# Will this change to a Trainium2 kernel pass its check?

The kernel runs 3 model parts in a row (loftr, wavlm, wan) on the 8 cores of one Trainium2 chip. It is written with Tile and Bass and kept as a source tree under src/, which a build step joins into one file. The check builds it, runs it in the instruction-level simulator with the race detector on, and compares the outputs with a reference. The source before the change passes.

## The change

~~~diff
--- a/src/schedule.py
+++ b/src/schedule.py
@@ -60,11 +60,12 @@
     window(x, w)
     loftr.rows_out(h, k, l)
     wan.keep_warm(h, k, 16)
-    with s.block(h, "stream_raw", gate=w["w_vn"]):
+    with s.block(h, "stream_raw", gate=w["w_vn"], small=[s.late]):
         wavlm_loads.loads(s, w, ins, ("o",))
         wan_loads.mod_columns(h, s, n, ins, 0)
         wavlm_loads.ffn_loads(s, w, ins)
         wan_loads.slot_columns(h, s, n, ins)
+        wan_loads.late_small(h, s.late, nc.sync, n, ins)
     wavlm.attention(h, k, w)
     wavlm.vector_table(h, k, w)
     wan.cond(h, k, n)
@@ -75,10 +76,8 @@
     wan.spread(h, k, n)
     wan.fold(h, n, range(0, 6))
     wan.keep_warm(h, k, 14)
-    with s.block(h, "stream_mod", gate=w["w_xg1"], small=[s.late]):
-        wan_loads.late_small(h, s.late, nc.sync, n, ins)
+    with s.block(h, "stream_mod", gate=w["w_xg1"]):
         wan_loads.mod_columns(h, s, n, ins, 1)
-        wan_loads.square(s, n, ins, "cq", range(0, 1))
     wavlm.feed_forward(h, k, w)
     x.scatter(*((flat(w[f"w_parts{c}"]), flat(w[f"w_part{c}"])) for c in range(2)))
     y0.send(x, l["l_ynat"], w["w_parts1"][:, :, :, :])
@@ -86,6 +85,7 @@
     wan.keep_warm(h, k, 8)
     with s.block(h, "stream_cq3", gate=w["w_parts1"]):
         wan_loads.square(s, n, ins, "cq", range(3, 4))
+        wan_loads.square(s, n, ins, "cq", range(0, 1))
     wavlm.finish(h, k, w)
     wan.input_norm(h, k, n, w)
     x.gather((flat(n["n_ng"]), flat3(n["n_wn"])))
~~~

## Review

The change moves late_small into the block stream_raw and the first square of cq behind the fourth. What does src/schedule.py order before and after these blocks, and how are s.block, s.late and the gates used there?

~~~text
$ cat -n src/schedule.py | sed -n '1,80p'
1	from src.common import consts
2	from src.common.arena import Arena, BF16
3	from src.common.exchange import ROWS, Exchange
4	from src.common.lanes import Hands, Lane
5	from src.common.root import Rows
6	from src.common.stream import Stream
7	from src.loftr import front as loftr_front
8	from src.loftr import layer as loftr
9	from src.loftr import plan as loftr_plan
10	from src.loftr.config import NA, NB
11	from src.wan import layer as wan
12	from src.wan import loads as wan_loads
13	from src.wan import plan as wan_plan
14	from src.wavlm import layer as wavlm
15	from src.wavlm import plan as wavlm_plan
16	from src.wavlm import qkv as wavlm_loads
17	from src.wavlm.exchange import window
18	def flat(t, pattern="p a b c -> p a (b c)"):
19	    return t[:, :, :, :].rearrange(pattern)
20	def flat3(t):
21	    return t[:, :, :].rearrange("p a b -> p (a b)")
22	def run(tc, ins, outs):
23	    nc = tc.nc
24	    arena = Arena(nc)
25	    h = Hands(tc)
26	    s = Stream(tc)
27	    x = Exchange(tc)
28	    s.small, s.rows, s.late, s.bias = (Lane(tc, None, n) for n in ("small", "rows", "late", "bias"))
29	    k = arena.plan(consts.ROWS)
30	    l, w, n = arena.plan(loftr_plan.ROWS), arena.plan(wavlm_plan.ROWS), arena.plan(wan_plan.ROWS)
31	    ins = {name: v[:] for name, v in ins.items()}
32	    ins["table"] = nc.inline_tensor(consts.table_data(), name="table_in")[:, :]
33	    ins["percore"] = nc.inline_tensor(consts.per_core_data().reshape(8 * 128, consts.PER_CORE), name="percore_in")[:, :]
34	    y0, y1 = Rows(nc, "y0_all", NA + NB, BF16), Rows(nc, "y1_all", NA, BF16)
35	    loftr.opening(h, s, k, l, ins)
36	    with s.block(h, "stream_loftr", small=[s.late, s.bias]):
37	        wan_loads.mem_rows(s, n, ins)
38	        wan_loads.cross_columns(s, n, ins)
39	        wan_loads.bias_rows(s.late, nc.sync, n, ins)
40	        for rows in (y0, y1):
41	            rows.clear(s.bias, nc.sync, k["zero"])
42	    wavlm.zeros(h, k, w)
43	    x.scatter((l["l_got"][:, :], l["l_send"][:, :]), pattern=ROWS)
44	    with s.block(h, "stream_loftr_o", gate=l["l_got"]):
45	        loftr_front.later_loads(s, l, ins, ("o",))
46	    loftr.queries(h, k, l)
47	    loftr.prefix(h, k, l)
48	    x.scatter((l["l_pab"][:, :], l["l_pre"][:, :]), pattern=ROWS)
49	    loftr.inside(h, k, l)
50	    wan.mem_columns(h, k, n)
51	    with s.block(h, "stream_wavlm", gate=l["l_pab"], small=[s.late, s.bias]):
52	        loftr_front.later_loads(s, l, ins, ("mup", "mdown"))
53	        wavlm_loads.bias_loads(s.bias, nc.sync, w, ins)
54	        wavlm_loads.loads(s, w, ins, ("k", "v", "q"))
55	        wavlm_loads.small_loads(h, s.late, nc.sync, k, w, ins)
56	        wan_loads.vector_rows(h, s.late, nc.sync, k["rows2"], ins)
57	    loftr.closing(h, k, l, n)
58	    loftr.feed_forward(h, k, l)
59	    wavlm.project(h, s, k, w, l["l_y"], l["l_y"][:, :, 0:NA])
60	    window(x, w)
61	    loftr.rows_out(h, k, l)
62	    wan.keep_warm(h, k, 16)
63	    with s.block(h, "stream_raw", gate=w["w_vn"]):
64	        wavlm_loads.loads(s, w, ins, ("o",))
65	        wan_loads.mod_columns(h, s, n, ins, 0)
66	        wavlm_loads.ffn_loads(s, w, ins)
67	        wan_loads.slot_columns(h, s, n, ins)
68	    wavlm.attention(h, k, w)
69	    wavlm.vector_table(h, k, w)
70	    wan.cond(h, k, n)
71	    wan.modulation(h, k, n, 0)
72	    x.gather((n["n_modg0"][:, :].rearrange("p (r c) -> p r c", r=8), n["n_msend0"][:, :]))
73	    wavlm.close_attention(h, k, w, l["l_y"], l["l_y"][:, :, 0:NA])
74	    x.gather(*((flat(w[f"w_xg{c}"]), flat3(w[f"w_nb{c}"])) for c in range(2)))
75	    wan.spread(h, k, n)
76	    wan.fold(h, n, range(0, 6))
77	    wan.keep_warm(h, k, 14)
78	    with s.block(h, "stream_mod", gate=w["w_xg1"], small=[s.late]):
79	        wan_loads.late_small(h, s.late, nc.sync, n, ins)
80	        wan_loads.mod_columns(h, s, n, ins, 1)
~~~

Lines 63 to 80 of src/schedule.py show stream_raw gated on w_vn and without s.late, while stream_mod is gated on w_xg1 and owns s.late for late_small. What follows stream_mod up to the end of run, and where are the blocks of cq loaded?

~~~text
$ cat -n src/schedule.py | sed -n '76,130p'
76	    wan.fold(h, n, range(0, 6))
77	    wan.keep_warm(h, k, 14)
78	    with s.block(h, "stream_mod", gate=w["w_xg1"], small=[s.late]):
79	        wan_loads.late_small(h, s.late, nc.sync, n, ins)
80	        wan_loads.mod_columns(h, s, n, ins, 1)
81	        wan_loads.square(s, n, ins, "cq", range(0, 1))
82	    wavlm.feed_forward(h, k, w)
83	    x.scatter(*((flat(w[f"w_parts{c}"]), flat(w[f"w_part{c}"])) for c in range(2)))
84	    y0.send(x, l["l_ynat"], w["w_parts1"][:, :, :, :])
85	    wan.rope_tables(h, k, n)
86	    wan.keep_warm(h, k, 8)
87	    with s.block(h, "stream_cq3", gate=w["w_parts1"]):
88	        wan_loads.square(s, n, ins, "cq", range(3, 4))
89	    wavlm.finish(h, k, w)
90	    wan.input_norm(h, k, n, w)
91	    x.gather((flat(n["n_ng"]), flat3(n["n_wn"])))
92	    wan.modulation(h, k, n, 1)
93	    x.gather((n["n_modg1"][:, :].rearrange("p (r c) -> p r c", r=8), n["n_msend1"][:, :]))
94	    wan.keep_warm(h, k, 10)
95	    with s.block(h, "stream_cq1", gate=n["n_ng"]):
96	        wan_loads.square(s, n, ins, "cq", range(1, 3))
97	        wan_loads.square(s, n, ins, "o", range(0, 2))
98	    wan.queries_keys(h, k, n)
99	    x.gather((n["n_sg"][:, :], n["n_srow"][:, :]), pattern="R p f -> S (R p) f")
100	    x.after(n["n_sg"][:, :])
101	    x.gather((n["n_kv2g"][:, :, :, :, :].rearrange("p r t a c -> p r (t a c)"), flat3(n["n_kvs2"][:, :, :, :].rearrange("p t a c -> p t (a c)"))),
102	             stream="quiet")
103	    wan.values_rope(h, k, n)
104	    wan.keep_warm(h, k, 6, bank=5)
105	    x.settle("quiet")
106	    with s.block(h, "stream_co", gate=n["n_sg"]):
107	        wan_loads.square(s, n, ins, "o", range(2, 4))
108	    wan.self_attention(h, k, n)
109	    x.scatter((flat(n["n_recv"]), flat(n["n_send"])))
110	    wan.keep_warm(h, k, 14)
111	    wan.spread_rest(h, n)
112	    wan.zeros(h, n)
113	    wavlm.rows_out(h, k, w)
114	    with s.block(h, "stream_last", gate=n["n_recv"]):
115	        wan_loads.square(s, n, ins, "co", range(0, 4))
116	    wan.token_stages(h, k, n, w)
117	    with s.block(h, "stream_ffn"):
118	        wan_loads.feed_forward(s, n, ins)
119	    x.gather(*((flat(n[f"n_hg{c}"]), flat3(n[f"n_h3{c}"])) for c in range(4)))
120	    y1.send(x, w["w_ynat"], n["n_hg3"][:, :, :, :])
121	    gate = nc.sync.keepalive_nop([nc.sync.lower_ap(n["n_hg3"][:, :, :, :])])
122	    with tc.issue_after(gate.ins):
123	        y0.store(nc.sync, outs[0][0 : 8 * NA, :], 0, NA)
124	        y0.store(nc.sync, outs[0][8 * NA :, :], NA, NB)
125	        y1.store(nc.sync, outs[1][:, :])
126	    wan.keep_warm(h, k, 12)
127	    x.settle_all()
128	    wan.feed_forward(h, k, n)
129	    x.scatter(*((flat(n[f"n_parts{c}"]), flat(n[f"n_part{c}"])) for c in range(4)))
130	    wan.finish(h, k, n)
~~~

The last results showed cq block 3 loaded at line 88, blocks 1 and 2 at line 96, and Stream imported from src.common.stream at line 6 of src/schedule.py. How does src/common/stream.py issue loads and count semaphores?

~~~text
$ cat -n src/common/stream.py | sed -n '1,50p'
1	from contextlib import contextmanager
2	from src.common.lanes import Lane
3	RING = 16
4	class Stream:
5	    def __init__(self, tc):
6	        self.tc = tc
7	        self.ring = [Lane(tc, tc.nc.sync, f"ring{i}") for i in range(RING)]
8	        self.turn = 0
9	        self.at = {}
10	    @contextmanager
11	    def block(self, h, name, gate=None, small=()):
12	        with h.section(name, [*self.ring, *small]):
13	            if gate is not None:
14	                sp = self.tc.nc.sync
15	                h.sp.up(sp.keepalive_nop([sp.lower_ap(gate[:])]))
16	                h.sp.holds(gate)
17	            yield
18	    def load(self, dst, src, holds, engine=None):
19	        lane = self.ring[self.turn % RING]
20	        self.turn += 1
21	        engine = engine or self.tc.nc.sync
22	        if lane.n:
23	            engine.wait_ge(lane.sem, lane.n)
24	        lane.up(engine.dma_start(out=dst, in_=src), 16)
25	        lane.holds(holds, at=lane.n)
26	        return lane, lane.n
27	    def tiles(self, key, dst, w, ks=None):
28	        src = weight_view(w)
29	        for i, k in enumerate(range(src.shape[1]) if ks is None else ks):
30	            self.at[(*key, k)] = self.load(dst[:, k if ks is None else i, :], src[:, k, :], dst)
31	def weight_view(w):
32	    return w.rearrange("(k p) n -> p k n", p=128)
~~~

Stream.block opens h.section with the ring and the small lanes, and load waits on its ring lane for its former count before it issues on nc.sync, in src/common/stream.py lines 11 to 26. What do Lane and Hands.section in src/common/lanes.py do with semaphores, holds and the lanes in extra?

~~~text
$ cat -n src/common/lanes.py | sed -n '1,70p'
1	from contextlib import contextmanager
2	LN_EXP, GELU = "natural_log_exp_and_others", "gelu_apprx_tanh_and_others"
3	class Lane:
4	    def __init__(self, tc, engine, name):
5	        self.e, self.sem, self.n, self.held = engine, tc.alloc_semaphore(name), 0, []
6	    def up(self, ins, by=1):
7	        ins.then_inc(self.sem, by)
8	        self.n += by
9	        return self.n
10	    def then(self, ins):
11	        self.wait(self, self.up(ins))
12	        return self.n
13	    def wait(self, lane, count):
14	        if count:
15	            self.e.wait_ge(lane.sem, count)
16	    def holds(self, *tensors, at=None):
17	        self.held.append((at, [t[:] for t in tensors]))
18	class Hands:
19	    def __init__(self, tc):
20	        self.tc, self.nc = tc, tc.nc
21	        nc = tc.nc
22	        self.pe, self.act, self.dve, self.pool = (
23	            Lane(tc, e, n) for e, n in ((nc.tensor, "pe"), (nc.scalar, "act"), (nc.vector, "dve"), (nc.gpsimd, "pool"))
24	        )
25	        self.sp = Lane(tc, nc.sync, "sp")
26	        self.lanes = [self.pe, self.act, self.dve, self.pool, self.sp]
27	        self._me = {}
28	        self.bank = [nc.alloc_psum_tensor(f"bank{i}", [128, 512]) for i in range(8)]
29	    def me(self, engine):
30	        key = str(engine.engine)
31	        if key not in self._me:
32	            self._me[key] = engine.partition_id()
33	        return self._me[key]
34	    def table(self, name):
35	        self.nc.scalar.preload_act_table_set(name)
36	    @contextmanager
37	    def section(self, name, extra=()):
38	        done = {}
39	        lanes = [*self.lanes, *extra]
40	        for lane in lanes:
41	            lane.n, lane.held = 0, []
42	        with self.tc.tile_critical(name=name, done=done):
43	            yield
44	            for lane in lanes:
45	                assert lane.n or not lane.held, f"{name}: {lane.sem} holds tensors but never counts"
46	                if lane.n:
47	                    done[(lane.sem, lane.n)] = []
48	                for at, tensors in lane.held:
49	                    done.setdefault((lane.sem, at or lane.n), []).extend(tensors)
~~~

In src/common/lanes.py lines 37 to 49 a section sets each lane's n and held to zero, opens tc.tile_critical and gives it the counts with the tensors they hold; s.late is shared by the sections of lines 36, 51 and 78 of src/schedule.py. Which tiles and which counts do the loaders late_small, square, mod_columns and slot_columns in src/wan/loads.py write?

~~~text
$ cat -n src/wan/loads.py | sed -n '1,80p'
1	from concourse import bass
2	from src.common.stream import weight_view
3	from src.wan.config import B_MOD, B_SLOT, B_UP, COND, G_CK, G_CQ, G_SLOT
4	def slots(me):
5	    return (me // 2) * 3 + (me % 2) * 2, (me // 2) * 3 + 1
6	def vector_rows(h, lane, engine, rows, ins):
7	    lane.holds(rows)
8	    def up(dst, src):
9	        lane.up(engine.dma_start(out=dst, in_=src), 16)
10	    def lines(name):
11	        return ins["wan_" + name].rearrange("(n p) -> n p", p=128)
12	    up(rows[COND : COND + 12, :], ins["wan_cond"].rearrange("o (n p) -> (o n) p", p=128))
13	    me = h.me(engine)
14	    up(rows[B_MOD : B_MOD + 3, :], lines("b_mod")[bass.ds(me * 3, 3), :])
15	    up(rows[B_MOD + 3 : B_MOD + 9, :], lines("b_mod")[bass.ds(me * 6 + 24, 6), :])
16	    heads = slots(me)
17	    for i, name in enumerate(("b_q", "b_k", "b_v")):
18	        for j in range(2):
19	            up(rows[B_SLOT + 2 * i + j : B_SLOT + 2 * i + j + 1, :], lines(name)[bass.ds(heads[j], 1), :])
20	    for i, name in enumerate(("g_qn", "g_kn")):
21	        for j in range(2):
22	            up(rows[G_SLOT + 2 * i + j : G_SLOT + 2 * i + j + 1, :], lines(name)[bass.ds(heads[j], 1), :])
23	    up(rows[G_CQ : G_CQ + 12, :], lines("g_cqn"))
24	    up(rows[G_CK : G_CK + 12, :], lines("g_ckn"))
25	    up(rows[B_UP : B_UP + 5, 0:112], ins["wan_b_up"].rearrange("(n p) -> n p", p=112))
26	def mem_rows(s, t, ins):
27	    s.tiles(("n", "mem"), t["n_mem"], ins["wan_mem"])
28	def cross_columns(s, t, ins):
29	    for i, name in enumerate(("w_ck", "w_cv")):
30	        src = weight_view(ins["wan_" + name])
31	        for q in range(3):
32	            rows = slice(4 * q, 4 * q + 4)
33	            s.load(t["n_wckv"][:, rows, i * 192 : i * 192 + 192], src[:, rows, :], t["n_wckv"])
34	def mod_columns(h, s, t, ins, part):
35	    me = h.me(h.nc.sync)
36	    first, width = (me * 384, 384) if part == 0 else (me * 768 + 3072, 768)
37	    src = weight_view(ins["wan_w_mod"])
38	    for q in range(4):
39	        rows = slice(3 * q, 3 * q + 3)
40	        s.load(t[f"n_wmod{part}"][:, rows, :], src[:, rows, bass.ds(first, width)], t[f"n_wmod{part}"])
41	def slot_columns(h, s, t, ins):
42	    me = h.me(h.nc.sync)
43	    first = (me // 2) * 3 + me % 2
44	    for i, name in enumerate(("w_q", "w_k", "w_v")):
45	        for q in range(3):
46	            rows = slice(4 * q, 4 * q + 4)
47	            s.load(t["n_raw"][:, rows, i, :], weight_view(ins["wan_" + name])[:, rows, bass.ds(first * 128, 256)], t["n_raw"])
48	def square(s, t, ins, name, parts):
49	    for q in parts:
50	        s.tiles(("n", name), t[f"n_w{name}{q}"], ins["wan_w_" + name], range(3 * q, 3 * q + 3))
51	def feed_forward(s, t, ins):
52	    src = weight_view(ins["wan_w_up"])
53	    for q in range(4):
54	        rows = slice(3 * q, 3 * q + 3)
55	        s.load(t["n_wup"][:, rows, :], src[:, rows, :], t["n_wup"])
56	    src = ins["wan_w_down"].rearrange("(k p) n -> p k n", p=112)
57	    for q in range(5):
58	        s.load(t["n_wdown"][:, q, :], src[:, q, :], t["n_wdown"])
59	def bias_rows(lane, engine, t, ins):
60	    for i, name in enumerate(("b_ck", "b_cv")):
61	        lane.up(engine.dma_start(out=t["n_bckv"][0:1, i * 192 : i * 192 + 192], in_=ins["wan_" + name].unsqueeze(0)), 16)
62	    lane.holds(t["n_bckv"])
63	def late_small(h, lane, engine, t, ins):
64	    for i, name in enumerate(("b_o", "b_cq", "b_co", "b_down")):
65	        lane.up(engine.dma_start(out=t["n_bias"][:, i, :], in_=ins["wan_" + name].rearrange("(n p) -> n p", p=128)), 16)
66	    half = h.me(engine) % 2
67	    for i, name in enumerate(("cos", "sin")):
68	        src = ins["wan_" + name].rearrange("(a p) d -> p a d", p=128)
69	        lane.up(engine.dma_start(out=t["n_csn"][:, i * 6 : i * 6 + 4, :], in_=src), 16)
70	        lane.up(engine.dma_start(out=t["n_csn"][:, i * 6 + 4 : i * 6 + 6, :], in_=src[:, bass.ds(half * 2, 2), :]), 16)
71	    lane.holds(t["n_bias"], t["n_csn"])
~~~

src/wan/loads.py lines 63 to 71 write n_bias and n_csn, 8 transfers of 16, and line 50 writes n_wcq0 for the moved square; hazards to close are an earlier write of n_bias and n_csn over live bytes, and a changed ring order for n_wcq0. Where are these three tiles placed and used?

~~~text
$ grep -rnE 'n_bias|n_csn|n_wcq|n_w\{|n_wmod|csn' src
src/wan/tokens.py:11:    return lambda k: t[f"n_w{name}{k // 3}"][:, k % 3, :]
src/wan/tokens.py:34:        h, banks=h.bank[2:4], w=quarters(t, "o"), x=mix, bias=t["n_bias"][:, 0, :], pick=k["pick64"],
src/wan/tokens.py:48:        h, banks=banks, w=quarters(t, "cq"), x=t["n_x2b"], bias=t["n_bias"][:, 1, :], pick=k["pick64"],
src/wan/tokens.py:50:    pe.holds(*(t[f"n_wcq{q}"] for q in range(4)), at=done[1])
src/wan/tokens.py:103:        h, banks=h.bank[2:4], w=quarters(t, "co"), x=t["n_cmix"], bias=t["n_bias"][:, 2, :], pick=k["pick64"],
src/wan/layer.py:47:        h.dve.holds(*_names(t, "csn", "dup", "cs"), h.bank[4])
src/wan/close.py:17:        done = ffn.fold(h, k, parts=parts[2 * b : 2 * b + 2], bias=t["n_bias"][:, 3, :], bank=bank, first=6 * b)
src/wan/rope.py:7:    dup = dve.up(nc.vector.tensor_copy(out, t["n_csn"][:, :, :].unsqueeze(3).to_broadcast([128, 12, 64, 2])))
src/wan/plan.py:3:    ("n_wmod0", [128, 12, 384], BF16, "W1", 36864),
src/wan/plan.py:4:    ("n_wmod1", [128, 12, 768], BF16, "W1", 46080),
src/wan/plan.py:6:    *((f"n_wcq{q}", [128, 3, 1536], BF16, "W1", 36864 + 9216 * q) for q in range(4)),
src/wan/plan.py:34:    ("n_bias", [12, 4, 128], BF16, "CK", 7264),
src/wan/plan.py:38:    ("n_csn", [128, 12, 64], BF16, "W1", 64512),
src/wan/mod.py:20:                bank[:, n : n + 1], lhsT=t[f"n_wmod{part}"][:, kk, n * 128 : n * 128 + 128], rhs=t["n_sc"][:, kk : kk + 1],
src/wan/loads.py:40:        s.load(t[f"n_wmod{part}"][:, rows, :], src[:, rows, bass.ds(first, width)], t[f"n_wmod{part}"])
src/wan/loads.py:50:        s.tiles(("n", name), t[f"n_w{name}{q}"], ins["wan_w_" + name], range(3 * q, 3 * q + 3))
src/wan/loads.py:65:        lane.up(engine.dma_start(out=t["n_bias"][:, i, :], in_=ins["wan_" + name].rearrange("(n p) -> n p", p=128)), 16)
src/wan/loads.py:69:        lane.up(engine.dma_start(out=t["n_csn"][:, i * 6 : i * 6 + 4, :], in_=src), 16)
src/wan/loads.py:70:        lane.up(engine.dma_start(out=t["n_csn"][:, i * 6 + 4 : i * 6 + 6, :], in_=src[:, bass.ds(half * 2, 2), :]), 16)
src/wan/loads.py:71:    lane.holds(t["n_bias"], t["n_csn"])
~~~

src/wan/plan.py places n_csn at W1 64512 and n_bias at CK 7264; it shows n_wmod0 at W1 36864 to 46080, exactly the bytes of n_wcq0, and n_wmod1 at 46080 to 64512. Which tiles of src/loftr/plan.py lie in W1 and CK?

~~~text
$ cat -n src/loftr/plan.py | sed -n '1,70p'
1	from src.common.arena import BF16, F32
2	ROWS = [
3	    ("l_wk", [128, 6, 768], BF16, "W1", 0),
4	    ("l_wv", [128, 6, 768], BF16, "W1", 9216),
5	    ("l_wq", [128, 6, 768], BF16, "W1", 18432),
6	    ("l_wo", [128, 6, 768], BF16, "W1", 27648),
7	    ("l_wup", [128, 6, 1536], BF16, "W1", 36864),
8	    ("l_wdown", [128, 12, 768], BF16, "W1", 55296),
9	    ("l_bias", [12, 5, 128], BF16, "CK", 7264),
10	    ("l_bv", [1, 768], BF16, "CK", 8544),
11	    ("l_vrows", [128, 128], BF16, "CK", 10080),
12	    ("l_xrow", [80, 768], BF16, "AC", 1856),
13	    ("l_xT", [128, 6, 80], BF16, "AC", 3392),
14	    ("l_c", [128, 6, 80], F32, "AC", 4352),
15	    ("l_sq", [128, 6, 80], BF16, "AC", 6272),
16	    ("l_rs", [128, 80], F32, "AC", 7232),
17	    ("l_n", [128, 6, 80], BF16, "AC", 7552),
18	    ("l_h", [128, 6, 80], BF16, "AC", 8512),
19	    ("l_kT", [128, 6, 80], BF16, "AC", 9472),
20	    ("l_e1", [128, 480], F32, "AC", 10432),
21	    ("l_e2", [128, 480], F32, "AC", 12352),
22	    ("l_qa", [128, 12, 128], BF16, "WM", 0),
23	    ("l_qb", [128, 12, 128], BF16, "WM", 3072),
24	    ("l_v1", [80, 12, 65], BF16, "AC", 16192),
25	    ("l_knat", [80, 768], BF16, "AC", 17760),
26	    ("l_send", [128, 780], BF16, "AC", 19296),
27	    ("l_got", [128, 780], BF16, "AC", 26496),
28	    ("l_pre", [128, 780], BF16, "AC", 28064),
29	    ("l_pab", [128, 780], BF16, "AC", 29632),
30	    ("l_sm", [80, 12, 128], BF16, "WM", 6144),
31	    ("l_x1", [128, 6, 80], F32, "AC", 36864),
32	    ("l_mix", [80, 768], BF16, "AC", 10432),
33	    ("l_mixT", [128, 6, 80], BF16, "AC", 12352),
34	    ("l_x1b", [128, 6, 80], BF16, "AC", 17760),
35	    ("l_hid", [128, 12, 80], BF16, "AC", 20864),
36	    ("l_y", [128, 6, 80], BF16, "AC", 22784),
37	    ("l_ynat", [80, 768], BF16, "AC", 23744),
38	]
~~~

The plans show n_csn (W1 64512 to 66048) inside l_wdown (W1 55296 to 73728), and n_bias (CK 7264 to 8288) over l_bias at CK 7264. The open question is what orders a section's transfers after older readers: which pages of docs describe tile_critical, done, the counts and the reuse of a semaphore between sections?

~~~text
$ grep -rnE 'done=|done count|tile_critical' docs
(library or docs, not printed)
~~~

The search pointed to docs/trainium-docs/programming-models/02-tile.md lines 118 to 160 on critical sections and line 147 on sections that share a semaphore. Do those lines make a later section wait for the readers of an earlier one, and is the wait put on the whole entry or on each access?

~~~text
$ cat -n docs/trainium-docs/programming-models/02-tile.md | sed -n '114,172p'
(library or docs, not printed)
~~~

Lines 147 to 160 of docs/trainium-docs/programming-models/02-tile.md say that counts start at each section's entry, that Tile orders aliased placements at the edges, and that an unlisted hand-placed tensor keeps the drains. Does wavlm.project in src/wavlm/layer.py, which is given s, or vector_table use ring or late counts directly, and which tiles does each section hold?

~~~text
$ cat -n src/wavlm/layer.py | sed -n '1,60p'
1	from src.common import ffn, vectors
2	from src.common.lanes import GELU, LN_EXP
3	from src.wan.config import ROWS_USED
4	from src.wavlm import attend, close, qkv
5	from src.wavlm.config import B_UP, FF_TILES, KT
6	def _names(t, *names):
7	    return [t["w_" + n] for n in names]
8	def project(h, s, k, t, src, view):
9	    with h.section("wavlm_qkv"):
10	        qkv.project(h, s, k, t, view)
11	        h.pe.holds(src, *_names(t, "wk", "wv", "wq", "bias", "bv"), k["pick64"], k["ones"], *h.bank[2:6])
12	        h.act.holds(t["w_qbd"], *h.bank[2:6])
13	        h.dve.holds(t["w_qbd"], *h.bank[2:6])
14	def vector_table(h, k, t):
15	    with h.section("vectors"):
16	        vectors.turn(h, k["vecs2"], k["rows2"], 0, ROWS_USED, k["ident"], h.bank[7])
17	        h.pe.holds(k["rows2"], k["ident"], h.bank[7])
18	        h.dve.holds(k["vecs2"], h.bank[7])
19	def zeros(h, k, t):
20	    with h.section("wavlm_zeros"):
21	        h.nc.gpsimd.memset(k["rows2"][:, :], 0.0)
22	        h.pool.up(h.nc.gpsimd.memset(t["w_qbd"][:, :, :, :], 0.0))
23	        h.pool.holds(t["w_qbd"], k["rows2"])
24	def attention(h, k, t):
25	    with h.section("wavlm_attend"):
26	        attend.window_attention(h, k, t)
27	        h.pe.holds(*_names(t, "kg", "qbd", "pos", "p", "vn", "pT"), k["ident"], k["flip"], *h.bank[0:5], h.bank[7])
28	        h.act.holds(*_names(t, "p", "pT", "neg", "sum", "mixT"), *h.bank[0:5])
29	        h.dve.holds(*_names(t, "p", "pT", "neg", "sum", "mixT"), *h.bank[0:5])
30	def close_attention(h, k, t, src, view):
31	    with h.section("wavlm_close"):
32	        used = [h.bank[2], *h.bank[6:8]]
33	        close.project(h, k, t, view)
34	        h.table(GELU)
35	        h.pe.holds(*_names(t, "mixT", "wo", "bias", "x1b", "sq"), k["pick64"], k["ones"], k["ident"], *used)
36	        h.act.holds(*_names(t, "x1", "x1b", "c", "sq", "rs", "n"), k["vecs2"], *used)
37	        h.dve.holds(*_names(t, "x1", "c", "rs", "n"), src, k["vecs2"], *used)
38	def feed_forward(h, k, t):
39	    with h.section("wavlm_ffn"):
40	        bias = k["vecs2"][:, B_UP : B_UP + FF_TILES]
41	        x = _names(t, "xg0", "xg1")
42	        have = ffn.up(h, x=x, w=t["w_wup"], bias=bias, hid=t["w_hid"], tiles=FF_TILES, rows=128, banks=h.bank)
43	        h.table(LN_EXP)
44	        ffn.down(h, hid=t["w_hid"], w=t["w_wdown"], part=_names(t, "part0", "part1"), tiles=FF_TILES, rows=128, banks=h.bank, have=have, reuse=FF_TILES)
45	        h.pe.holds(*x, *_names(t, "wup", "wdown", "hid"), *h.bank)
46	        h.act.holds(t["w_hid"], k["vecs2"], *h.bank)
47	        h.dve.holds(*h.bank)
48	def finish(h, k, t):
49	    with h.section("wavlm_finish"):
50	        used = [h.bank[2], *h.bank[6:8]]
51	        close.finish(h, k, t)
52	        h.pe.holds(*_names(t, "parts0", "parts1", "bias", "x2b", "sq"), k["pick64"], k["ident"], k["ones"], *used)
53	        h.dve.holds(*_names(t, "x2", "n", "c", "rs", "y"), k["vecs2"], *used)
54	        h.act.holds(*_names(t, "x2", "x2b", "c", "sq", "rs", "y"), k["vecs2"], *used)
55	def rows_out(h, k, t):
56	    with h.section("wavlm_rows"):
57	        close.token_major(h, k, t)
58	        h.pe.holds(t["w_y"], k["ident"], h.bank[3])
59	        h.act.holds(t["w_ynat"], h.bank[3])
~~~

project in src/wavlm/layer.py lines 8 to 13 uses no late or ring count, and src/wan/layer.py line 47 holds n_csn on DVE. For the bytes of l_wdown and l_bias one side remains: which counts do the last loftr sections in src/loftr/layer.py give them?

~~~text
$ cat -n src/loftr/layer.py | sed -n '28,86p'
28	        have = front.first_norm(h, k, t, x)
29	        h.pe.wait(h.pool, picks)
30	        h.act.wait(h.pool, zeroed)
31	        h.dve.wait(h.pool, zeroed)
32	        kT, v1 = front.keys_values(h, s, k, t, have)
33	        front.states(h, k, t, kT, v1)
34	        used = [*h.bank[0:6], h.bank[7]]
35	        h.pe.holds(*_names(t, "xrow", "kT", "knat", "v1", "h", "wk", "wv", "bias", "bv", "vrows"), *used)
36	        h.pe.holds(*(k[n] for n in ("ident", "ones", "pick80")))
37	        h.dve.holds(*_names(t, "xT", "c", "sq", "rs", "n", "h", "kT", "e1", "v1", "send"), *used)
38	        h.dve.holds(*(k[n] for n in ("ident", "ones", "vecs")))
39	        h.act.holds(*_names(t, "c", "sq", "e1", "v1", "knat", "send", "n", "h"), k["vecs"], *used)
40	        h.pool.holds(*_names(t, "qa", "qb", "sm"), *(k[n] for n in ("flip", "swap", "causal", "pick80", "pick64", "earlier", "every", "percore", "cols", "table", "eye", "zero")))
41	def queries(h, k, t):
42	    with h.section("loftr_queries"):
43	        front.queries(h, k, t)
44	        warm(h, k, h.bank[3], 4)
45	        h.pe.holds(*_names(t, "wq", "h", "bias"), k["ident"], k["pick80"], h.bank[6], h.bank[3])
46	        h.act.holds(t["l_e2"])
47	        h.dve.holds(*_names(t, "e2", "qa", "qb"), h.bank[6])
48	def inside(h, k, t):
49	    with h.section("loftr_inside"):
50	        attend.inside(h, k, t)
51	        vectors.turn(h, k["vecs"], t["l_vrows"], 12, 24, k["ident"], h.bank[6])
52	        h.pe.holds(*_names(t, "kT", "qa", "qb", "vrows"), k["ident"], *h.bank[4:7])
53	        h.dve.holds(t["l_sm"], k["causal"], k["vecs"], *h.bank[4:7])
54	def prefix(h, k, t):
55	    with h.section("loftr_prefix"):
56	        attend.before(h, k, t)
57	        h.pe.holds(t["l_got"], k["earlier"], k["every"], *h.bank[0:2])
58	        h.act.holds(t["l_pre"], h.bank[0])
59	        h.dve.holds(t["l_pre"], h.bank[1])
60	def closing(h, k, t, n):
61	    with h.section("loftr_close"):
62	        counts = []
63	        banks = [h.bank[3], h.bank[4]]
64	        mixed = attend.mix(h, k, t, filler(h, k, h.bank[1]))
65	        x1, x1b = close.project(h, k, t, mixed)
66	        close.second_norm(h, k, t, x1b, lambda: counts.extend(crosskv.project(h, k, n, banks)))
67	        h.table(GELU)
68	        crosskv.store(h, n, banks, counts)
69	        h.pe.holds(*_names(t, "mix", "mixT", "x1b", "sq", "wo", "bias"), n["n_memT"], n["n_wckv"], n["n_bckv"], *h.bank[1:6])
70	        h.pe.holds(*(k[n] for n in ("ident", "ones", "pick80")))
71	        h.dve.holds(*_names(t, "rs", "mix", "x1", "xT", "c", "sq", "n", "h"), k["vecs"], *h.bank[1:6])
72	        h.act.holds(*_names(t, "mixT", "x1", "x1b", "c", "sq", "n", "h"), k["vecs"], *h.bank[1:6])
73	def feed_forward(h, k, t):
74	    with h.section("loftr_mlp"):
75	        close.feed_forward(h, k, t)
76	        warm(h, k, h.bank[1], 2)
77	        h.table(LN_EXP)
78	        used = [*h.bank[0:2], *h.bank[6:8]]
79	        h.pe.holds(*_names(t, "h", "hid", "wup", "wdown", "bias"), k["pick80"], k["ident"], *used)
80	        h.dve.holds(*_names(t, "x1", "y"), h.bank[0])
81	        h.act.holds(t["l_hid"], *h.bank[6:8])
82	def rows_out(h, k, t):
83	    with h.section("loftr_rows"):
84	        close.token_major(h, k, t)
85	        h.pe.holds(t["l_y"], k["ident"], h.bank[1])
86	        h.act.holds(t["l_ynat"], h.bank[1])
~~~

The section loftr_mlp in src/loftr/layer.py calls close.feed_forward and holds l_wdown and l_bias on the tensor engine at line 79. Is the tensor-engine count held for them raised after the last of their matmuls in src/loftr/close.py, or before it?

~~~text
$ cat -n src/loftr/close.py | sed -n '1,60p'
1	from concourse import mybir
2	from src.common import matmul, norms
3	from src.common.warm import filler
4	from src.loftr.config import B_M, EPS, G_M, KT, N
5	ALU, ACT = mybir.AluOpType, mybir.ActivationFunctionType
6	BF16 = mybir.dt.bfloat16
7	def project(h, k, t, mixed):
8	    nc, pe, act, dve = h.nc, h.pe, h.act, h.dve
9	    matmul.bias_cols(nc, h.bank[5][:, 0:480], t["l_bias"][0:6, 2, :], k["pick80"], 6, N)
10	    pe.wait(act, mixed)
11	    done = pe.up(matmul.weight_cols(nc, h.bank[5], t["l_wo"], t["l_mixT"], range(KT), 6, N))
12	    dve.wait(pe, done)
13	    x1 = dve.up(nc.vector.tensor_tensor(t["l_x1"][:, :, :], h.bank[5][:, 0:480].rearrange("p (k n) -> p k n", n=N), t["l_xT"][:, :, :], ALU.add))
14	    act.wait(dve, x1)
15	    return x1, act.up(nc.scalar.copy(t["l_x1b"][:, :, :], t["l_x1"][:, :, :]))
16	def second_norm(h, k, t, x1b, between):
17	    norms.center_and_scale(
18	        h, x=t["l_x1"][:, :, :], xb=t["l_x1b"], ready=lambda i: i or h.pe.wait(h.act, x1b), ones=k["ones"][:, :],
19	        banks=(h.bank[1], h.bank[2]), c=t["l_c"][:, :, :], sq=t["l_sq"][:, :, :], rs=t["l_rs"][:, :],
20	        out=t["l_n"][:, :, :], kt=KT, n=N, eps=EPS, fill=filler(h, k, h.bank[3]), gaps=(3, 0),
21	    )
22	    between()
23	    return norms.gain_and_bias(h, x=t["l_n"], out=t["l_h"], gain=k["vecs"][:, G_M : G_M + KT], bias=k["vecs"][:, B_M : B_M + KT], kt=KT)
24	def feed_forward(h, k, t):
25	    nc, pe, act, dve = h.nc, h.pe, h.act, h.dve
26	    hid = []
27	    for part in range(2):
28	        bank = h.bank[6 + part]
29	        matmul.bias_cols(nc, bank[:, 0:480], t["l_bias"][0:12, 4, :], k["pick80"], 6, N, first=part * 6)
30	        done = pe.up(matmul.weight_cols(nc, bank, t["l_wup"], t["l_h"], range(KT), 6, N, first=part * 6))
31	        act.wait(pe, done)
32	        hid.append(act.up(nc.scalar.activation(
33	            t["l_hid"][:, part * 6 : part * 6 + 6, :], bank[:, 0:480].rearrange("p (k n) -> p k n", n=N), ACT.Gelu_apprx_tanh)))
34	    matmul.bias_cols(nc, h.bank[0][:, 0:480], t["l_bias"][0:6, 3, :], k["pick80"], 6, N)
35	    for part in range(2):
36	        pe.wait(act, hid[part])
37	        ins = matmul.weight_cols(nc, h.bank[0], t["l_wdown"], t["l_hid"], range(6 * part, 6 * part + 6), 6, N, last=part == 1)
38	    done = pe.up(ins)
39	    dve.wait(pe, done)
40	    return dve.up(nc.vector.tensor_tensor(
41	        t["l_y"][:, :, :], h.bank[0][:, 0:480].rearrange("p (k n) -> p k n", n=N), t["l_x1"][:, :, :], ALU.add))
42	def token_major(h, k, t):
43	    nc, pe, act = h.nc, h.pe, h.act
44	    view = h.bank[1][0:N, 0:384].bitcast(BF16)
45	    for i in range(KT):
46	        ins = nc.tensor.transpose(view[:, i * 128 : (i + 1) * 128], t["l_y"][:, i, :], k["ident"][:, :])
47	    act.wait(pe, pe.up(ins))
48	    return act.up(nc.scalar.copy(t["l_ynat"][:, :], view))
~~~

src/loftr/close.py lines 34 to 38 raise the tensor-engine count after the last l_bias and l_wdown matmuls. The question left is whether the changed kernel builds, runs and matches the reference.

## Verdict

1. The change writes n_bias and n_csn at the end of stream_raw instead of stream_mod, and n_wcq0 after n_wcq3 in stream_cq3.
2. n_csn (W1 64512 to 66048) lies in l_wdown and n_bias (CK 7264 to 8288) over l_bias. Their last tensor-engine reads (src/loftr/close.py 34 to 37) precede the raise at line 38, and src/loftr/layer.py 79 holds both tiles at the section's final tensor-engine count. The Tile page says that with done= Tile holds an instruction of the body back until the preceding work on its tensors is done, and that at a body's edges tensors which alloc_sbuf_tensor_at placed on shared bytes under different names are ordered like one tensor, so the earlier write waits too.
3. n_wmod1 ends at 46080 + 12*768*2 = 64512, so it leaves n_csn intact. n_wcq3 still follows rope_tables, whose DVE read is held (src/wan/layer.py 47).
4. n_wcq0 has the bytes of n_wmod0. Its read comes in token_stages, behind listed ring counts.
5. s.late is passed to stream_raw, so its count restarts and both tiles are listed. vector_table still waits for the stream_wavlm count. Increments follow the completed former count and values accumulate, so a later increment cannot satisfy that wait early.
6. Sync order: the new waits concern loftr_mlp, traced before the w_vn gate; stream_cq3 has six ring loads on sixteen lanes.
7. The heaviest risk is step 5, the shared late semaphore; it comes out ordered. The Tile lowering itself was not read, so passing is likely.

Forecast: passes.

## The check

~~~text
tile_stack_loftr_wavlm_wan.py: 40 modules, 2064 lines
Relative error of output 0 in the simulator: 3.018e-03
Relative error of output 1 in the simulator: 8.434e-03
Relative error of output 2 in the simulator: 8.074e-03
1 passed
~~~

## What the pass rests on

The check passed, 3 outputs with relative errors of at most 8.434e-03. Among the choices that carry the change, n_csn keeps bytes apart from n_raw, whose nine transfers come last before late_small in the same body, on sixteen lanes, with no wait for them in between. Which pages of docs say whether the race detector orders two DMA transfers of one engine's queue?

~~~text
$ grep -rnE 'RaceCondition|SemaphoreRace|race detector' docs
(library or docs, not printed)
~~~

The search in docs pointed to docs/trainium-docs/engines/05-dma-engines.md, whose line 528 concerns one DMA that names a destination element more than once, and line 529 an accumulating DMA whose bytes some other access touches as well. Which lines there or beside them say whether transfers of one queue finish in order?

~~~text
$ grep -rnE '(same|one) (queue|ring).{0,80}(order|overlap|FIFO)|in order|out of order|write-write|WAW|no order' docs/trainium-docs/engines/05-dma-engines.md
(library or docs, not printed)
~~~

Line 425 of docs/trainium-docs/engines/05-dma-engines.md says of descriptors that share a queue and an SDMA engine that the completion of a later one does not promise that an earlier one has finished writing. The block stream_raw puts no wait on the n_raw transfers before late_small. Does the check report a fault, and of which kind, once n_csn takes the first bytes of n_raw?

The choice of W1 64512 for n_csn keeps the early write of late_small off the bytes that the same stream_raw body loads. Tile adds no waits between instructions of one body, and nothing in stream_raw waits for the ring counts of the n_raw transfers before late_small. At W1 0, n_csn takes 12*64*2 = 1536 bytes per partition, which is row 0 of n_raw (3*256*2 = 1536 bytes). The first transfers of w_q, w_k and w_v then write the bytes that the cos and sin transfers write, unordered. The kernel should fail in the run with a race between two transfers.

~~~diff
--- a/src/wan/plan.py
+++ b/src/wan/plan.py
@@ -35,7 +35,7 @@
     ("n_bckv", [1, 384], BF16, "CK", 5152),
     ("n_wn", [128, 6, 64], BF16, "AC", 29888),
     ("n_ng", [128, 8, 6, 64], BF16, "W2", 18432),
-    ("n_csn", [128, 12, 64], BF16, "W1", 64512),
+    ("n_csn", [128, 12, 64], BF16, "W1", 0),
     ("n_dup", [128, 12, 128], BF16, "W2", 24576),
     ("n_cs", [128, 2, 768], BF16, "WM", 24576),
     ("n_kq", [128, 1792], BF16, "AC", 0),
~~~

Data race: the build likely succeeds, and the race detector likely raises RaceCondition between a transfer into n_raw and a transfer into n_csn in stream_raw. If it orders them by queue, a conflicting read of n_raw is next likeliest.

~~~text
tile_stack_loftr_wavlm_wan.py: 40 modules, 2064 lines
E   concourse.bass_interp.WorkerRaceCondition: Worker process crashed during simulation: 1 (exit code 1), 2 (exit code 1), 3 (exit code 1), 4 (exit code 1), 5 (exit code 1), 6 (exit code 1), 7 (exit code 1), 8 (exit code 1)
E   Worker 1 raised bass_rust.RaceCondition: Single-core race (core 0)
E   WRITE(timed_kernel/n_csn_237) without proper synchronization with prior op WRITE(timed_kernel/n_raw_212) that updates ring12 to 96, but this WRITE only waited on ring12 >= 80. Both are SDMA packets (numbered per (queue, engine) ring, over the whole run, in the order their producers registered them): prior is packets on HWDGE queue of SP (qSPDynamicHW) engines 0,1,2,3,4,5,6,7,8,9,10,11,12,13,14,15 (#124 on engine 0); current is packets on HWDGE queue of SP (qSPDynamicHW) engines 0,1,2,3,4,5,6,7,8,9,10,11,12,13,14,15 (#137 on engine 0): same ring (engine 0), but no packet from #124 up to (not including) #137 carries DMB or WB, and a bit on the later packet itself orders nothing before it. Remedy: DMB or WB on the earlier packet (or one between them) if the producer can set it, else wait the earlier DMA's semaphore before issuing the later one.
E   Prior Instruction I-2766 :  SP DMACopy out=[dt.bfloat16@timed_kernel/n_raw_212_set:[[9216, 128], [768, 4], [1, 256]], R64[SP_bcreg0_lo:SP_bcreg0_hi]] in=[dt.bfloat16@wan_w_q_set:R[SP_tmp_8499][[1536, 128], [196608, 4], [1, 256]], R64[SP_bcreg0_lo:SP_bcreg0_hi]] queue=qSPDynamicHW mode=Copy oob_is_err=True cce_op=AluOpType.bypass single_packet=False ant_dge_precooked=True  update:S[ring12]+=16 layer=timed_kernel
E   Current Instruction I-2787 :  SP DMACopy out=[dt.bfloat16@timed_kernel/n_csn_237_set:[[768, 128], [64, 4], [1, 64]]] in=[dt.bfloat16@wan_cos_set:[[64, 128], [8192, 4], [1, 64]]] queue=qSPDynamicHW mode=Copy oob_is_err=True cce_op=AluOpType.bypass single_packet=False ant_dge_precooked=True  update:S[late]+=16 layer=timed_kernel
E   Prior WRITE AP: PhysicalAccessPattern(ap=[[9216, 128], [768, 4], [1, 256]], offset=0, dtype=dt.bfloat16, dynamic_ap_info=None, memref='timed_kernel/n_raw_212', memsetref='timed_kernel/n_raw_212_set', shape_register=None, bass_ap=None)
E   Current WRITE AP: PhysicalAccessPattern(ap=[[768, 128], [64, 4], [1, 64]], offset=0, dtype=dt.bfloat16, dynamic_ap_info=None, memref='timed_kernel/n_csn_237', memsetref='timed_kernel/n_csn_237_set', shape_register=None, bass_ap=None)
E   Shadow view of prior WRITE:1267
E   Shadow view of current WRITE:1320
E   Prior Instruction Traceback:
E     File "test_sim_stack_loftr_wavlm_wan.py", line 1161, in test_tile_stack_loftr_wavlm_wan
E       _rtest()
E     File "test_sim_stack_loftr_wavlm_wan.py", line 867, in test_tile_stack_loftr_wavlm_wan
E       _ret = tile_stack_loftr_wavlm_wan_kernel(tc, ins, outs)
E     File "src/main.py:17, in tile_stack_loftr_wavlm_wan_kernel
E       schedule__run(tc, ins, outs)
E     File "src/schedule.py:67, in schedule__run
E       wan_loads__slot_columns(h, s, n, ins)
E     File "src/wan/loads.py:47, in wan_loads__slot_columns
E       s.load(t["n_raw"][:, rows, i, :], common_stream__weight_view(ins["wan_" + name])[:, rows, wan_loads__bass.ds(first * 128, 256)], t["n_raw"])
E     File "src/common/stream.py:24, in load
E       lane.up(engine.dma_start(out=dst, in_=src), 16)
E   Current Instruction Traceback:
E     File "test_sim_stack_loftr_wavlm_wan.py", line 1161, in test_tile_stack_loftr_wavlm_wan
E       _rtest()
E     File "test_sim_stack_loftr_wavlm_wan.py", line 867, in test_tile_stack_loftr_wavlm_wan
E       _ret = tile_stack_loftr_wavlm_wan_kernel(tc, ins, outs)
E     File "src/main.py:17, in tile_stack_loftr_wavlm_wan_kernel
E       schedule__run(tc, ins, outs)
E     File "src/schedule.py:68, in schedule__run
E       wan_loads__late_small(h, s.late, nc.sync, n, ins)
E     File "src/wan/loads.py:69, in wan_loads__late_small
E       lane.up(engine.dma_start(out=t["n_csn"][:, i * 6 : i * 6 + 4, :], in_=src), 16)
E   caused by RuntimeError: in instruction I-2787: OpDebugInfo(OpDebugInfoData { op_name: None, tensorizer_id: None, filename: Some("tile_stack_loftr_wavlm_wan.py"), lineno: Some(1594), bass_funcname: Some("wan_loads__late_small"), kernel_name: Some("test_tile_stack_loftr_wavlm_wan:timed_kernel"), 
E   (The other workers' errors are in this exception's `raised`, and on stderr.)
1 failed
~~~

## Why

In the changed kernel, src/schedule.py calls late_small at the end of stream_raw, after slot_columns has issued the n_raw transfers, with no wait for them between. n_csn at W1 64512 shares no bytes with n_raw, and the kernel passed. With n_csn moved to W1 0 and nothing else changed, worker 1 raised RaceCondition: the cos transfer into n_csn, counted on late, wrote bytes of an n_raw transfer of w_q that raises ring12 to 96, after waiting only for ring12 >= 80. That run bears out the placement of n_csn; the runs do not isolate the reuse of late, the order against l_wdown and l_bias, or the moved n_wcq0 load. In these runs, late and ring transfers of one body passed on separate bytes, and raced when n_csn lay on row 0 of n_raw with no wait between them.

Read before the verdict: src/schedule.py:1-80, src/schedule.py:76-130, src/common/stream.py:1-50, src/common/lanes.py:1-70, src/wan/loads.py:1-80, src/loftr/plan.py:1-70, docs/trainium-docs/programming-models/02-tile.md:114-172, src/wavlm/layer.py:1-60, src/loftr/layer.py:28-86, src/loftr/close.py:1-60.
